# Will this change to a Trainium2 kernel pass its check?

The kernel runs 3 model parts in a row (llama1b, internvit, internlm) on the 8 cores of one Trainium2 chip. It is written with Tile and Bass and kept as a source tree under src/, which a build step joins into one file. The check builds it, runs it in the instruction-level simulator with the race detector on, and compares the outputs with a reference. The source before the change passes.

## The change

~~~diff
--- a/src/common/consts.py
+++ b/src/common/consts.py
@@ -18,9 +18,8 @@
     pool.mark(nc.gpsimd.memset(a.pick[:], 0.0))
     pool.settle()
     for place, value in ((a.kT[64:128], 0.0), (a.kT[64:65], 1.0), (a.qT[64:128], 0.0)):
-        e.at["pads"] = pool.mark(nc.gpsimd.memset(place, value))
+        e.at["pads"] = e.at["fills"] = pool.mark(nc.gpsimd.memset(place, value))
         pool.settle()
-    e.at["fills"] = pool.mark(nc.gpsimd.memset(a.own[:], 0.0))
 def bias_rows(e):
     nc, a, pool = e.nc, e.arena, e.pool
     e.at["half"] = pool.mark(nc.gpsimd.memset(a.half[:], -0.5))
--- a/src/common/env.py
+++ b/src/common/env.py
@@ -2,7 +2,7 @@
 from src.common.banks import Banks
 from src.common.exchange import Exchange
 from src.common.lanes import Gate, Lane
-from src.common.places import SLOTS
+from src.common.places import NOW
 from src.common.stream import Stream
 class Env:
     def __init__(self, tc, ins, outs):
@@ -14,7 +14,7 @@
         self.gates, self.at = [], {}
         self.arena = Arena(nc)
         self.banks = Banks(nc)
-        self.stream = Stream(self, self.arena.slots, SLOTS)
+        self.stream = Stream(self, self.arena.slots, NOW)
         self.exchange = Exchange(self)
     def gate(self, name, tensors):
         g = Gate(self.tc, name, tensors)
--- a/src/common/places.py
+++ b/src/common/places.py
@@ -1,9 +1,11 @@
 from math import prod
 from src.common.names import BF, F32
 SLOT, SLOTS = 8192, 12
+NOW = 10
 TOP = SLOT * SLOTS
 LATE = (TOP + 96448, TOP + 104640, TOP + 22048)
 PLAN = {
+    "hX": (SLOT * NOW, [128, 8, 768], BF),
     "ident": (TOP, [128, 128], BF),
     "mask": (TOP + 256, [128, 128], BF),
     "pick": (TOP + 512, [128, 208], BF),
@@ -34,6 +36,8 @@
     "hTA": (TOP + 22048, [128, 8, 768], BF),
     "silu": (TOP + 34336, [128, 2, 384], F32),
     "pT": (TOP + 37408, [128, 2, 6, 4, 128], BF),
+    "xnX": (TOP + 49696, [128, 2048], BF),
+    "hsX": (TOP + 53792, [128, 16, 3, 16], BF),
     "part": (TOP + 49696, [128, 3, 2048], BF),
     "recvA": (TOP + 61984, [128, 3, 2048], BF),
     "recvB": (TOP + 74272, [128, 3, 2048], BF),
--- a/src/common/stream.py
+++ b/src/common/stream.py
@@ -1,4 +1,4 @@
-SHARING = 29
+SHARING = 26
 class Stream:
     def __init__(self, e, tensors, now):
         self.e, self.tensors, self.gates = e, tensors, {}
--- a/src/common/vectors.py
+++ b/src/common/vectors.py
@@ -22,10 +22,10 @@
         e.at[name] = gate.raise_by(16)
 def load_biases(e):
     rows = e.arena.vecrows
-    e.act.wait(e.at["fills"])
+    e.sp.wait(e.at["fills"])
     gate = e.gate("biases", [rows])
     for name, (at, n) in BIASES.items():
-        e.nc.scalar.dma_start(out=rows[at : at + n, :], in_=e.ins[name][:].rearrange("(k p) -> k p", p=128)).then_inc(gate.sem, 16)
+        e.nc.sync.dma_start(out=rows[at : at + n, :], in_=e.ins[name][:].rearrange("(k p) -> k p", p=128)).then_inc(gate.sem, 16)
         e.at["bias_rows"] = gate.raise_by(16)
 def turn_biases(e):
     a, b = e.arena, e.banks.next(e.pe)
--- a/src/llama/config.py
+++ b/src/llama/config.py
@@ -1,4 +1,5 @@
 from src.common.config import Attention
 TILES, WIDTH = 6, 2048
+ROWS = (slice(0, 48), slice(64, 112))
 ATTENTION = Attention("1", 4, TILES, True, "adaa", q="qT", k="kT", v="v", p="pT", mix="mix", mixT="mixT", small="small", reads=1024, inv=16)
 
--- a/src/llama/front.py
+++ b/src/llama/front.py
@@ -3,7 +3,9 @@
 from src.common.names import AF
 from src.common.norm import inv_sqrt
 from src.common.turn import scaled, turn
+from src.llama import own
 from src.llama.config import TILES, WIDTH
+DIRECT = 3
 def factors(e, t):
     nc, a, act = e.nc, e.arena, e.act
     x, ss = e.stream.tensor(("x", t))[:, 0:WIDTH], a.small[:, t : t + 1]
@@ -30,25 +32,32 @@
 def project(e, t):
     queries(e, t)
     keys_values(e, t)
+def tokens(e, t, k):
+    if t < DIRECT:
+        return e.arena.xT[:, t % 2, k, :], e.at["xT", t, k // 8]
+    return own.turned(e, t, k), e.at["hX", "got"]
 def queries(e, t):
-    a, pe = e.arena, e.pe
+    pe = e.pe
     b, wq = e.banks.next(pe), view(e.stream.tensor("w_q"), [16, 256])
     for k in range(16):
-        pe.wait(e.at["xT", t, k // 8], e.stream.mark["w_q", k // 8])
-        e.nc.tensor.matmul(out=b.f[:, 0:256], lhsT=a.xT[:, t % 2, k, :], rhs=wq[:, k, :], start=k == 0, stop=k == 15)
+        x, ready = tokens(e, t, k)
+        pe.wait(ready, e.stream.mark["w_q", k // 8])
+        e.nc.tensor.matmul(out=b.f[:, 0:256], lhsT=x, rhs=wq[:, k, :], start=k == 0, stop=k == 15)
     e.at["q", t] = b
 def keys_values(e, t):
     nc, a, pe, act = e.nc, e.arena, e.pe, e.act
     b, wkv = e.at["q", t], view(e.stream.tensor("w_kv"), [2, 16, 64])
     pe.wait(e.stream.mark["w_kv"])
     for k in range(16):
-        ins = nc.tensor.matmul(out=b.f[:, 256:384], lhsT=a.xT[:, t % 2, k, :], rhs=wkv[:, :, k, :], start=k == 0, stop=k == 15)
+        ins = nc.tensor.matmul(out=b.f[:, 256:384], lhsT=tokens(e, t, k)[0], rhs=wkv[:, :, k, :], start=k == 0, stop=k == 15)
     e.at["qkv", t] = pe.mark(ins)
     if t == TILES - 1:
         e.stream.release("w_q", e.at["qkv", t])
         e.stream.release("w_kv", e.at["qkv", t])
-    act.wait(e.at["qkv", t], e.at["rs", t], e.at.get(("turned", t - 2)))
-    rs = a.small[:, 8 + t : 9 + t]
+        for slot in (10, 11):
+            e.stream.join(slot, e.at["qkv", t])
+    act.wait(e.at["qkv", t], e.at.get(("rs", t)), e.at.get(("turned", t - 2)))
+    rs = a.small[:, 8 + t : 9 + t] if t < DIRECT else 1.0
     e.at["qk", t] = act.mark(nc.scalar.activation(out=a.qk[:, t % 2], in_=b.f[:, 0:320], func=AF.Copy, scale=rs))
     b.free = e.at["v", t] = act.mark(nc.scalar.activation(out=a.v[:, t, 0, 0:64], in_=b.f[:, 320:384], func=AF.Copy, scale=rs))
 
--- a/src/llama/middle.py
+++ b/src/llama/middle.py
@@ -1,27 +1,18 @@
-from concourse import bass
 from src.common import rows, vectors
 from src.common.names import AF, AXIS, OP
 from src.common.norm import inv_sqrt, over_rms
 from src.common.turn import columns, scaled
-from src.llama.config import TILES, WIDTH
-ROWS = (slice(0, 48), slice(64, 112))
-def own(e, pid):
-    nc, a = e.nc, e.arena
-    gate = e.gate("own", [a.own])
+from src.llama.config import ROWS, WIDTH
+def clear(e):
     e.pool.wait(e.at["pick"], e.at["fills"])
     e.pool.settle()
-    e.at["x1_zero"] = e.pool.mark(nc.gpsimd.memset(a.x1[32:64, :], 0.0))
+    e.at["x1_zero"] = e.pool.mark(e.nc.gpsimd.memset(e.arena.x1[32:64, :], 0.0))
     e.pool.settle()
-    e.sp.wait(e.at["fills"])
-    for t in range(TILES):
-        r = rows.first_row(t)
-        nc.sync.dma_start(out=a.own[r : r + 16, :], in_=e.ins["llama1b_x"][bass.ds(pid * 16 + 128 * t, 16), :]).then_inc(gate.sem, 16)
-        e.at["own"] = gate.raise_by(16)
 def residual(e, half):
     nc, a, act, dve = e.nc, e.arena, e.act, e.dve
     rw, recv = ROWS[half], a.recvB if half else a.recvA
     e.pe.wait(e.at["pick"])
-    dve.wait(e.at["own"], e.at["pick"], e.at["x1_zero"])
+    dve.wait(e.at["own", half], e.at["pick"], e.at["x1_zero"])
     sq = a.small[rw, 40:44]
     cols = [slice(512 * q, 512 * q + 512) for q in range(4)]
     for q0 in (0, 2):
--- /dev/null
+++ b/src/llama/own.py
@@ -0,0 +1,34 @@
+from concourse import bass
+from src.common import vectors
+from src.common.names import AF, OP
+from src.common.norm import inv_sqrt, over_rms
+from src.common.rows import first_row
+from src.common.turn import columns
+from src.llama.config import ROWS, WIDTH
+def load(e, lane, pid, half):
+    a = e.arena
+    gate = e.gate(f"own{half}", [a.own])
+    for t in range(3 * half, 3 * half + 3):
+        r = first_row(t)
+        lane.eng.dma_start(out=a.own[r : r + 16, :], in_=e.ins["llama1b_x"][bass.ds(pid * 16 + 128 * t, 16), :]).then_inc(gate.sem, 16)
+        e.at["own", half] = gate.raise_by(16)
+def norm(e, _=0):
+    nc, a, act, rw = e.nc, e.arena, e.act, ROWS[1]
+    ss, rs = a.small[rw, 46:47], a.small[rw, 47:48]
+    act.wait(e.at["own", 1])
+    squared = act.mark(nc.scalar.activation(out=a.xnX[rw, :], in_=a.own[rw, :], func=AF.Square, accum_out=ss))
+    e.at["normedX"] = over_rms(e, a.own, a.xnX, rs, rw, 0, inv_sqrt(e, rs, ss, 1.0 / WIDTH, squared, rw))
+def spread(e, _=0):
+    nc, a, dve, g = e.nc, e.arena, e.dve, vectors.gain(e, "llama1b_g_a")
+    dve.wait(e.at["llama1b_g_a"])
+    def evacuate(b, k0, turned):
+        dve.wait(turned)
+        src = b.b[:].rearrange("p (k n) -> p k n", k=8)[:, :, 0:48].rearrange("p k (s i) -> p k s i", i=16)
+        gain = g[:, k0 : k0 + 8].unsqueeze(2).unsqueeze(3).broadcast_to([128, 8, 3, 16])
+        out = a.hsX[:, :, :, k0 : k0 + 8].rearrange("p i s k -> p k s i")
+        return dve.mark(nc.vector.tensor_tensor(out=out, in0=src, in1=gain, op=OP.mult))
+    last = columns(e, a.xnX, ROWS[1], 16, e.at["normedX"], evacuate)
+    e.exchange.send("hX", a.hX[:], a.hsX[:].rearrange("p i s k -> p (i s k)"), [a.hX, a.hsX], [last], repeat="R p f -> S p R f")
+def turned(e, t, k):
+    return e.arena.hX[:].rearrange("p r (i m) -> p (r i) m", i=16)[:, :, 16 * (t - 3) + k]
+
--- a/src/llama/plan.py
+++ b/src/llama/plan.py
@@ -1,4 +1,5 @@
 from src.common.stream import blocks, features, view
+FIRST = 5
 def loads(ins):
     w = lambda name: ins["llama1b_w_" + name]
     x = lambda t: (("x", t), lambda s: [(s[:, 0:2048], ins["llama1b_x"][128 * t : 128 * t + 128, :])])
@@ -7,7 +8,7 @@
         ("w_q", lambda s: [(view(s, [16, 256])[:, 8 * i : 8 * i + 8], features(w("q")[:, :], 16)[:, 8 * i : 8 * i + 8]) for i in range(2)]),
         x(1),
         ("w_kv", lambda s: [(view(s, [16, 64], 1024 * i), features(w(c)[:, :], 16)) for i, c in enumerate("kv")]),
-        *(x(t) for t in range(2, 6)),
+        x(2),
         ("w_o", lambda s: [(view(s, [2, 2048]), blocks(w("o")[:, :]))]),
     ]
     for j in range(0, 8, 2):
--- a/src/llama/rotary.py
+++ b/src/llama/rotary.py
@@ -1,10 +1,12 @@
 from src.common.names import OP
 from src.common.turn import turn
-def load(e, t):
-    gate = e.gate(f"trig{t}", [e.arena.trig])
+def load(e, lo, hi):
+    gate = e.gate(f"trig{lo}", [e.arena.trig])
     for i, name in enumerate(("cos", "sin")):
-        e.nc.scalar.dma_start(out=e.arena.trig[:, i, t], in_=e.ins["llama1b_" + name][128 * t : 128 * t + 128, :]).then_inc(gate.sem, 16)
-        e.at["trig", t] = gate.raise_by(16)
+        src = e.ins["llama1b_" + name][128 * lo : 128 * hi, :].rearrange("(t p) n -> p t n", p=128)
+        e.nc.sync.dma_start(out=e.arena.trig[:, i, lo:hi], in_=src).then_inc(gate.sem, 16)
+        done = gate.raise_by(16)
+    e.at.update({("trig", t): done for t in range(lo, hi)})
 def products(e, t):
     nc, a, dve, pool = e.nc, e.arena, e.dve, e.pool
     qk, ra, rb = a.qk[:, t % 2], a.rot_a, a.rot_b
--- a/src/llama/tail.py
+++ b/src/llama/tail.py
@@ -2,7 +2,7 @@
 from src.common.stream import view
 from src.common.matmul import share
 from src.common.names import OP
-from src.llama.middle import ROWS
+from src.llama.config import ROWS
 PIECE_PLACE = (("partL", 0), ("partL", 1), ("partR", 0), ("partR", 1), ("partL", 2), ("partL", 0), ("partL", 1))
 PIECE_SEND = ("r0", "r0", "r2", "r2", "r4", "r5", "r5")
 LEFT_SENDS = ((0, 2), (2, 4), (4, 5))
--- a/src/orders.py
+++ b/src/orders.py
@@ -1,6 +1,6 @@
 ATTENTION1 = """
-    f0 F0 q0 f1 F1 k0 R0 Q1 h0 H0 R1 F2 f2 F3 f3 S0 h1 Q2 D0 H1 F4 f4 M0 R2 Q3 h2 H2 S1 S2 D1 T0 M1 Q4 R3 D2 h3 H3 V0 M2 T1 X0 S3 D3 V1
-    T2 R4 W0 X1 V2 W1 X2 F5 f5 W2 h4 q5 H4 M3 k5 S4 R5 D4 T3 h5 V3 H5 M4 X3 A0 E0 w3 W3 B0 T4 S5 D5 V4 M5 X4 T5 W4 V5 X5 W5"""
+    F0 N0 q0 P0 f0 F1 k0 f1 R0 Q1 h0 H0 R1 F2 f2 S0 h1 Q2 D0 H1 M0 R2 S1 D1 T0 Q3 h2 H2 S2 M1 Q4 R3 D2 h3 H3 V0 M2 T1 X0 S3 D3 V1
+    T2 R4 W0 X1 V2 W1 X2 W2 h4 q5 H4 M3 k5 S4 R5 D4 T3 h5 V3 H5 M4 X3 A0 E0 w3 W3 B0 T4 S5 D5 V4 M5 X4 T5 W4 V5 X5 W5"""
 HIDDEN = "G0 G1 G2 A1 E1 G3 g4 B1 u4 G5 G6 G7 I0 I1 I2 I3 I4 I5 I6 I7"
 HAND_OVER = "L1 L2 L3 L4 L5 a0 n0 R0 p0 r2 a1 n1 r3 r4 p1 b0"
 LAYER2 = "r5 Q0 R3 Q1 v0 S0 D0 S1 S2"
--- a/src/schedule.py
+++ b/src/schedule.py
@@ -6,19 +6,17 @@
 from src.common.sections import section
 from src.internlm import plan as lm_plan
 from src.internvit import plan as iv_plan
-from src.llama import plan, rotary
-FIRST_LOADS = 13
+from src.llama import own, plan, rotary
 def start(e):
     loads = [*plan.loads(e.ins), *iv_plan.loads(e.ins), *lm_plan.loads(e.ins)]
-    e.stream.want(*loads[:FIRST_LOADS])
+    e.stream.want(*loads[: plan.FIRST])
+    rotary.load(e, 0, 3)
     vectors.load_gains(e, ["llama1b_g_a"], e.nc.scalar)
+    own.load(e, e.act, e.nc.scalar.partition_id(), 1)
     warm.start(e, 12)
-    rotary.load(e, 0)
     e.nc.scalar.preload_act_table_set(steps.EXP)
-    rotary.load(e, 1)
     consts.fill(e)
-    rotary.load(e, 2)
-    return loads[FIRST_LOADS:]
+    return loads[plan.FIRST :]
 def in_flight(*parts):
     return [way + part for way in ("got_", "sent_") for part in parts]
 def run(tc, ins, outs):
@@ -27,14 +25,14 @@
     e.y = rank0.buffers(nc, BF)
     queues = {mybir.EngineType.SP, mybir.EngineType.Activation}
     with tc.manual_schedule(engines=queues):
-        with section(e, "main", ["load32", "load33", "load34"]):
+        with section(e, "main", ["load29", "load30", "load31"]):
             held = start(e)
             pid = nc.sync.partition_id()
             steps.run_early(e, orders.ATTENTION1 + " " + orders.HIDDEN, pid, held)
             steps.run_late(e, orders.HAND_OVER)
             steps.run_late(e, orders.LAYER2)
         rank0.store(e, nc.sync, pid, "y0", (1, 6))
-        with section(e, "layer2", ["load36", *in_flight("y1a", "y1b")]):
+        with section(e, "layer2", ["load33", *in_flight("y1a", "y1b")]):
             steps.run_late(e, orders.LAYER2B)
         rank0.store(e, nc.sync, pid, "y0", (0, 6), rank0.RIGHT)
         rank0.store(e, nc.sync, pid, "y0", (0, 1))
--- a/src/steps.py
+++ b/src/steps.py
@@ -11,9 +11,9 @@
 from src.internvit import project as iv_project
 from src.internvit import tail as iv_tail
 from src.internvit import up as iv_up
-from src.llama import attention, front, hidden, middle, rotary, tail
+from src.llama import attention, front, hidden, middle, own, rotary, tail
 EARLY = {
-    "F": front.columns, "f": front.factors, "Q": front.project, "q": front.queries, "k": front.keys_values, "R": rotary.products,
+    "N": own.norm, "P": own.spread, "F": front.columns, "f": front.factors, "Q": front.project, "q": front.queries, "k": front.keys_values, "R": rotary.products,
     "h": rotary.sums, "H": rotary.heads, "S": attention.scores, "D": attention.maxima,
     "M": attention.max_rows, "T": attention.weights, "V": attention.values, "X": attention.columns, "W": attention.output,
     "A": middle.residual, "E": middle.scale, "B": middle.spread, "G": lambda e, j: hidden.run(e, 0, j), "I": lambda e, j: hidden.run(e, 1, j),
@@ -27,26 +27,31 @@
     "b": rank0.part, "w": warm.keep, "y": lm_front.norm, "z": lm_front.spread, "K": lm_up.run, "J": lm_down.run, "O": lm_tail.run,
 }
 EXP, GELU, SILU = "natural_log_exp_and_others", "gelu_apprx_tanh_and_others", "silu_and_others"
+def more(e, held, n, mark):
+    e.sp.wait(mark)
+    e.stream.want(*held[:n])
+    del held[:n]
 def after_early(e, step, pid, held):
-    if step == "F0":
-        for t in (3, 4, 5):
-            rotary.load(e, t)
-    elif step == "k0":
+    if step == "k0":
         consts.picker(e)
-    elif step == "F3":
+    elif step == "F2":
+        rotary.load(e, 3, 6)
         vectors.load_biases(e)
         vectors.load_gains(e, [n for n in vectors.GAINS if n != "llama1b_g_a"], e.nc.sync)
+        more(e, held, 3, e.at["hX", "got"])
     elif step == "Q2":
         consts.bias_rows(e)
     elif step == "W0":
-        middle.own(e, pid)
+        middle.clear(e)
+        own.load(e, e.sp, pid, 0)
         vectors.turn_biases(e)
-    if step == "B0":
+    elif step == "A0":
+        more(e, held, 2, e.at["o2", "got"])
+    elif step == "B0":
         attention.send(e, 3)
-    if step in ("B0", "B1"):
-        now = held[:4] if step == "B0" else held[4:]
-        e.sp.wait(e.at["h" + step[1], "got"])
-        e.stream.want(*now)
+        more(e, held, 4, e.at["h0", "got"])
+    elif step == "B1":
+        more(e, held, len(held), e.at["h1", "got"])
     elif step == "W5":
         through = [lane.last() for lane in (e.pe, e.act, e.dve, e.pool)]
         e.stream.join(12, *through)
~~~

## Review

The change moves own loading, adds an exchange hX and places tiles hX, xnX and hsX over existing offsets. Which tiles share those offsets in the placement table, and how is memory laid out?

~~~text
$ cat -n src/common/places.py | sed -n '1,80p'
1	from math import prod
2	from src.common.names import BF, F32
3	SLOT, SLOTS = 8192, 12
4	TOP = SLOT * SLOTS
5	LATE = (TOP + 96448, TOP + 104640, TOP + 22048)
6	PLAN = {
7	    "ident": (TOP, [128, 128], BF),
8	    "mask": (TOP + 256, [128, 128], BF),
9	    "pick": (TOP + 512, [128, 208], BF),
10	    "cols": (TOP + 928, [128, 8], F32),
11	    "gains": (TOP + 960, [128, 80], BF),
12	    "z": (TOP + 1312, [128, 2, 4, 65], BF),
13	    "small": (TOP + 2368, [128, 48], F32),
14	    "eps": (TOP + 2560, [128, 1], F32),
15	    "small2": (TOP + 112832, [128, 64], F32),
16	    "biased": (TOP + 113088, [128, 128], BF),
17	    "bias49": (TOP + 113344, [128, 32], BF),
18	    "half": (TOP + 113408, [128, 1], F32),
19	    "x1": (TOP + 2592, [128, 2048], F32),
20	    "own": (TOP + 10784, [128, 2048], BF),
21	    "y0": (TOP + 10784, [128, 2048], BF),
22	    "xn": (TOP + 14880, [128, 2048], BF),
23	    "junk": (TOP + 14880, [128, 2048], BF),
24	    "xn2": (TOP + 14880, [128, 1024], BF),
25	    "brow": (TOP + 16928, [33, 1024], BF),
26	    "hs": (TOP + 18976, [128, 2, 16, 48], BF),
27	    "vecrows": (TOP + 18976, [128, 128], BF),
28	    "hs2a": (TOP + 18976, [128, 8, 32], BF),
29	    "hs2b": (TOP + 19488, [128, 8, 48], BF),
30	    "hs3a": (TOP + 20256, [128, 8, 16], BF),
31	    "hs3b": (TOP + 20512, [128, 8, 64], BF),
32	    "hs4": (TOP + 21536, [128, 16, 16], BF),
33	    "blank": (TOP + 22048, [128, 512], BF),
34	    "hTA": (TOP + 22048, [128, 8, 768], BF),
35	    "silu": (TOP + 34336, [128, 2, 384], F32),
36	    "pT": (TOP + 37408, [128, 2, 6, 4, 128], BF),
37	    "part": (TOP + 49696, [128, 3, 2048], BF),
38	    "recvA": (TOP + 61984, [128, 3, 2048], BF),
39	    "recvB": (TOP + 74272, [128, 3, 2048], BF),
40	    "xT": (TOP + 86560, [128, 2, 16, 128], BF),
41	    "qkT": (TOP + 94752, [128, 5, 768], BF),
42	    "v": (TOP + 102432, [128, 6, 1, 65], BF),
43	    "qk": (TOP + 103232, [128, 2, 5, 64], F32),
44	    "rot_a": (TOP + 105792, [128, 5, 64], F32),
45	    "rot_b": (TOP + 107072, [128, 5, 64], F32),
46	    "turned": (TOP + 108352, [128, 2, 5, 64], BF),
47	    "trig": (TOP + 109632, [128, 3, 6, 32], BF),
48	    "mix": (TOP + 110784, [128, 2, 4, 64], BF),
49	    "mixT": (TOP + 111808, [128, 2, 2, 128], BF),
50	    "hTB": (TOP + 37408, [128, 8, 768], BF),
51	    "hid": (TOP + 49696, [128, 8, 768], BF),
52	    "partL": (TOP + 61984, [128, 5, 1024], BF),
53	    "recvL": (TOP + 72224, [128, 5, 1024], BF),
54	    "recvR": (TOP + 22048, [128, 7, 1024], BF),
55	    "flat": (TOP + 91680, [128, 1024], BF),
56	    "h2Ta": (TOP + 36384, [128, 8, 256], BF),
57	    "h2Tb": (TOP + 40480, [128, 8, 384], BF),
58	    "v2": (TOP + 46624, [128, 5, 2, 65], BF),
59	    "v2T": (TOP + 47936, [128, 640], BF),
60	    "mix2": (TOP + 47936, [128, 2, 2, 64], BF),
61	    "mix2T": (TOP + 48448, [128, 2, 1, 128], BF),
62	    "q2T": (TOP + 82464, [128, 2, 640], BF),
63	    "k2T": (TOP + 85024, [128, 2, 640], BF),
64	    "p2T": (TOP + 66080, [128, 2, 5, 2, 128], BF),
65	    "part2": (TOP + 36384, [128, 5, 1024], BF),
66	    "recv2": (TOP + 72224, [128, 5, 1024], BF),
67	    "wo2": (TOP + 87584, [128, 1024], BF),
68	    "partR": (TOP + 89632, [128, 2, 1024], BF),
69	    "x1b": (TOP + 87584, [128, 1024], F32),
70	    "h3Ta": (TOP + 93728, [128, 8, 128], BF),
71	    "h3Tb": (TOP + 36384, [128, 8, 512], BF),
72	    "hid2": (TOP + 82464, [128, 4, 640], BF),
73	    "recvM": (TOP + 46624, [128, 1, 1024], BF),
74	    "partM": (TOP + 61984, [128, 5, 1024], BF),
75	    "y1": (TOP + 91680, [128, 1024], BF),
76	    "h4T": (TOP + 49696, [128, 8, 256], BF),
77	    "recv4a": (TOP + 53792, [128, 8, 96], BF),
78	    "recv4b": (TOP + 55328, [128, 8, 96], BF),
79	    "y4": (TOP + 56864, [128, 128], BF),
80	    "part4a": (TOP + 57888, [128, 8, 96], BF),
~~~

The listing is the table before the change; the lines that the diff adds place hX at slots 10 and 11, and xnX and hsX on the bytes of part. Hazards: hX against slots 10 and 11, part against hsX, unfilled own, gate counts, and queue orders. How does the stream hand out slots and sharing?

~~~text
$ cat -n src/common/stream.py | sed -n '1,80p'
1	SHARING = 29
2	class Stream:
3	    def __init__(self, e, tensors, now):
4	        self.e, self.tensors, self.gates = e, tensors, {}
5	        self.queue, self.free, self.slot_of, self.mark, self.n = [], [(s, ()) for s in range(now)], {}, {}, 0
6	        self.touched = set()
7	    def want(self, *loads):
8	        self.queue += loads
9	        self.feed()
10	    def feed(self):
11	        e = self.e
12	        while self.queue and self.free:
13	            key, parts = self.queue.pop(0)
14	            s, marks = self.free.pop(0)
15	            self.n += 1
16	            e.sp.wait(*marks)
17	            if self.n > SHARING or s not in self.gates:
18	                self.gates[s] = e.gate(f"load{self.n:02d}", [self.tensors[s]])
19	            gate = self.gates[s]
20	            how = {} if key[0] == "x" or key in ("w_q", "w_kv", "w_o") else dict(max_dma_last_dim=2048)
21	            for i, (out, src) in enumerate(parts(self.tensors[s])):
22	                if i and key == "w_q":
23	                    gate = e.gate(f"load{self.n:02d}b", [self.tensors[s]])
24	                e.nc.sync.dma_start(out=out, in_=src, **how).then_inc(gate.sem, 16)
25	                self.mark[key] = self.mark[key, i] = gate.raise_by(16)
26	            self.slot_of[key] = s
27	            self.touched.add(s)
28	    def tensor(self, key):
29	        self.touched.add(self.slot_of[key])
30	        return self.tensors[self.slot_of[key]]
31	    def release(self, key, *marks):
32	        self.free.append((self.slot_of[key], marks))
33	        self.feed()
34	    def join(self, slot, *marks):
35	        self.free.append((slot, marks))
36	        self.feed()
37	def view(slot, shape, at=0):
38	    n = 1
39	    for s in shape:
40	        n *= s
41	    names = "abcd"[: len(shape)]
42	    return slot[:, at : at + n].rearrange(f"p ({' '.join(names)}) -> p {' '.join(names)}", **dict(zip(names, shape)))
43	def features(w, k):
44	    return w.rearrange("(p k) n -> p k n", k=k)
45	def blocks(w):
46	    return w.rearrange("(k p) n -> p k n", p=128)
~~~

How does the exchange send order its data, its gates and its receive counts?

~~~text
$ cat -n src/common/exchange.py | sed -n '1,80p'
1	from src.common.names import ALL
2	class Exchange:
3	    def __init__(self, e):
4	        self.e, self.first, self.sent = e, True, []
5	    def send(self, name, out, src, tensors, after, repeat=None, rearrange=None, **sizes):
6	        e = self.e
7	        got, sent = e.gate("got_" + name, tensors[:1]), e.gate("sent_" + name, tensors[1:])
8	        e.pool.wait(*after, *self.sent[:-3])
9	        extra = dict(bir_kernel_barrier=ALL) if self.first else {}
10	        self.first = False
11	        kind = dict(repeat=repeat) if repeat else dict(rearrange=rearrange)
12	        e.nc.gpsimd.remote_dma_broadcast_einops(out, src, remote_sem=got.sem, local_sem=sent.sem, sizes=sizes or None, **kind, **extra)
13	        e.at[name, "got"] = got.raise_by(16)
14	        e.at[name, "sent"] = sent.raise_by(e.nc.gpsimd.remote_dma_broadcast_local_sem_inc)
15	        self.sent.append(e.at[name, "sent"])
16	    def credit(self, name, buffers, after):
17	        e = self.e
18	        gate, said = e.gate("credit_" + name, []), e.gate("said_" + name, [])
19	        e.pool.wait(*after)
20	        word = e.nc.gpsimd.remote_sem_update_broadcast(gate.sem, said.sem, replica_group_size=8, release=buffers)
21	        e.at[name] = gate.raise_by(word.ins.remote_sem_inc())
22	        e.at[name, "sent"] = said.raise_by(word.ins.local_sem_inc())
~~~

Sends record their local completion, and a later send waits for all but the last three. hsX lies under row 1 of part (53792 is 49696 plus 4096). Who writes part, and does any wait cover the hX send?

~~~text
$ cat -n src/llama/attention.py | sed -n '1,80p'
1	from src.common import mix, softmax
2	from src.common.stream import view
3	from src.common.rows import BY_ROWS
4	from src.llama.config import ATTENTION as C
5	def scores(e, t):
6	    softmax.scores(e, C, t, [e.at["heads", t], e.at["mask"], e.at["pads"]])
7	def maxima(e, t):
8	    softmax.maxima(e, C, t)
9	def max_rows(e, t):
10	    softmax.max_rows(e, C, t)
11	def weights(e, t):
12	    softmax.weights(e, C, t)
13	def values(e, t):
14	    mix.values(e, C, t)
15	def columns(e, t):
16	    mix.columns(e, C, t)
17	def output(e, t):
18	    a = e.arena
19	    part = a.part[:, t % 3, :]
20	    mix.output(e, C, t, view(e.stream.tensor("w_o"), [2, 2048]), part, [e.stream.mark["w_o"]], [e.at.get((f"o{t - 3}", "sent"))])
21	    if t == C.tiles - 1:
22	        e.stream.release("w_o", e.at["1part", t, "pe"])
23	    if t != 3:
24	        send(e, t)
25	def send(e, t):
26	    a = e.arena
27	    dst = a.recvB if t > 2 else a.recvA
28	    after = [e.at["1part", t, q] for q in range(4)]
29	    e.exchange.send(f"o{t}", dst[:, t % 3 : t % 3 + 1, :], a.part[:, t % 3 : t % 3 + 1, :], [dst, a.part], after, **BY_ROWS)
~~~

What do columns and turn wait on?

~~~text
$ cat -n src/common/turn.py | sed -n '1,80p'
1	from src.common.names import OP
2	def turn(e, bank, pieces, width=128):
3	    for i, piece in enumerate(pieces):
4	        n = piece.shape[0]
5	        at = bank.b[0 : piece.free_size(), width * i : width * i + n]
6	        lo = piece.start_partition()
7	        ins = e.nc.tensor.transpose(out=at, in_=piece, identity=e.arena.ident[lo : lo + n, lo : lo + n])
8	    return e.pe.mark(ins)
9	def columns(e, src, rows, blocks, ready, evacuate):
10	    block = src[:, 0 : 128 * blocks].rearrange("p (f k) -> p k f", k=blocks)
11	    e.pe.wait(*ready)
12	    for k0 in range(0, blocks, 8):
13	        b = e.banks.next(e.pe)
14	        b.free = evacuate(b, k0, turn(e, b, [block[rows, k0 + k, :] for k in range(8)]))
15	    return b.free
16	def scaled(e, out, src, gain, bias=None):
17	    nc, dve = e.nc, e.dve
18	    n = out.shape[2]
19	    wide = lambda v: v.unsqueeze(2).broadcast_to([128, v.shape[1], n])
20	    read = dve.mark(nc.vector.tensor_tensor(out=out, in0=src, in1=wide(gain), op=OP.mult))
21	    if bias is None:
22	        return read, read
23	    dve.wait(read)
24	    return read, dve.mark(nc.vector.tensor_tensor(out=out, in0=out, in1=wide(bias), op=OP.add))
~~~

attention.py line 20 makes tiles 0 to 2 wait on no send, since o-3 to o-1 do not exist. Line 8 of exchange.py skips the last three sends. Which engine writes part row 1, after which waits?

~~~text
$ cat -n src/common/mix.py | sed -n '1,60p'
1	from src.common.matmul import share
2	from src.common.names import OP
3	from src.common.turn import turn
4	def values(e, c, t, ready=(), free=()):
5	    nc, a, pe, dve = e.nc, e.arena, e.pe, e.dve
6	    p, v, n = getattr(a, c.p), getattr(a, c.v), t + 1 if c.causal else c.tiles
7	    b = e.banks.next(pe)
8	    pe.wait(e.at[c.tag + "exp", t], *ready)
9	    for h in range(c.heads):
10	        for r in range(n):
11	            ins = nc.tensor.matmul(out=b.f[:, 65 * h : 65 * h + 65], lhsT=p[:, t % 2, r, h, :], rhs=v[:, r, h % v.shape[2], :], start=r == 0, stop=r == n - 1)
12	    e.at[c.tag + "values", t] = pe.mark(ins)
13	    o = b.f[:, 0 : 65 * c.heads].rearrange("p (h n) -> p h n", h=c.heads)
14	    at = c.inv + c.heads * (t % 2)
15	    inv = getattr(a, c.small)[:, at : at + c.heads].unsqueeze(2)
16	    dve.wait(e.at[c.tag + "values", t], e.at.get((c.tag + "mix", t - 2)))
17	    dve.wait(dve.mark(nc.vector.reciprocal(out=inv, in_=o[:, :, 64:65])), e.at.get((c.tag + "mixT", t - 2)), *free)
18	    halves, heads = (lambda x: x.rearrange("p (e j) n -> p e j n", e=2)), getattr(a, c.mix)[:, t % 2].rearrange("p (j e) n -> p e j n", e=2)
19	    b.free = e.at[c.tag + "mix", t] = dve.mark(nc.vector.tensor_tensor(out=heads, in0=halves(o[:, :, 0:64]), in1=halves(inv).broadcast_to([128, 2, c.heads // 2, 64]), op=OP.mult))
20	def columns(e, c, t):
21	    a, dve, mix, mixT = e.arena, e.dve, getattr(e.arena, c.mix), getattr(e.arena, c.mixT)
22	    b = e.banks.next(e.pe)
23	    e.pe.wait(e.at[c.tag + "mix", t])
24	    n = c.heads // 2
25	    e.at[c.tag + "mixT", t] = turn(e, b, [mix[:, t % 2, 2 * j : 2 * j + 2, :] for j in range(n)])
26	    dve.wait(e.at[c.tag + "mixT", t], e.at.get((c.tag + "part", t - 2, "pe")))
27	    b.free = e.at[c.tag + "mixed", t] = dve.mark(dve.copy(mixT[:, t % 2], b.b[:, 0 : 128 * n].rearrange("p (j n) -> p j n", j=n)))
28	def output(e, c, t, wo, part, ready=(), free=()):
29	    mixT = getattr(e.arena, c.mixT)
30	    e.pe.wait(e.at[c.tag + "mixed", t], *ready)
31	    for q, lane in enumerate(c.out_lanes):
32	        cols = slice(512 * q, 512 * q + 512)
33	        pairs = [(mixT[:, t % 2, j, :], wo[:, j, cols]) for j in range(c.heads // 2)]
34	        e.at[c.tag + "part", t, "pe"], e.at[c.tag + "part", t, q] = share(e, pairs, part[:, cols], e.act if lane == "a" else e.dve, free)
~~~

Where does the library define the broadcast and its two semaphores?

~~~text
$ grep -rnE 'def remote_dma_broadcast|local_sem' lib/concourse
(library or docs, not printed)
~~~

Does share wait on anything besides the matmul before it writes part?

~~~text
$ cat -n src/common/matmul.py | sed -n '1,40p'
1	from src.common.names import AF
2	def chain(e, out, pairs, start=True, stop=True):
3	    last = len(pairs) - 1
4	    for i, (lhsT, rhs, *marks) in enumerate(pairs):
5	        e.pe.wait(*marks)
6	        ins = e.nc.tensor.matmul(out=out, lhsT=lhsT, rhs=rhs, start=start and i == 0, stop=stop and i == last)
7	    return e.pe.mark(ins)
8	def share(e, pairs, dst, lane, free=()):
9	    rows = dst.shape[0]
10	    b = e.banks.next(e.pe)
11	    done = chain(e, b.f[0:rows, 0 : dst.shape[1]], pairs)
12	    lane.wait(done, *free)
13	    b.free = lane.mark(lane.copy(dst, b.f[0:rows, 0 : dst.shape[1]]))
14	    return done, b.free
15	def product(e, gate, up, silu, out, view, free_silu=(), free_out=()):
16	    nc, act, dve = e.nc, e.act, e.dve
17	    (bg, mg), (bu, mu) = gate, up
18	    act.wait(mg, *free_silu)
19	    bg.free = act.mark(nc.scalar.activation(out=silu, in_=bg.f[:, 0:384], func=AF.Silu))
20	    dve.wait(mu, bg.free, *free_out)
21	    bu.free = dve.mark(nc.vector.tensor_mul(out=out, in0=view(bu.f[:, 0:384]), in1=view(silu)))
22	    return bu.free
~~~

Which lines use own, y0 or part, so that an unfilled row could be read?

~~~text
$ grep -rnE '\.own\b|\.y0\b|"y0"|"own"|\.vecrows|at\["fills"\]|\.part\b|\.hTA|ROWS' src
src/llama/tail.py:5:from src.llama.middle import ROWS
src/llama/tail.py:20:    e.exchange.send(f"l{i}", a.recvL[:, lo:hi, :], a.partL[:, lo:hi, :], [a.recvL, a.partL], [e.at["left", hi, q] for q in range(2)], **rows.BY_ROWS)
src/llama/tail.py:25:        e.at["y0 clear"] = e.pool.mark(e.nc.gpsimd.memset(e.arena.y0[lo : lo + 32, 0:1024], 0.0))
src/llama/tail.py:28:    nc, a, dve, rw = e.nc, e.arena, e.dve, ROWS[half]
src/llama/tail.py:35:        b.free = e.at["y0", half, q] = dve.mark(nc.vector.tensor_tensor(out=a.y0[rw, cols[q]], in0=b.f[rows.home(rw, q), :], in1=a.x1[rw, cols[q]], op=OP.add))
src/llama/tail.py:49:    e.exchange.send(f"r{lo}", a.recvR[:, lo:hi, :], part[:, s : s + hi - lo, :], [a.recvR, part], after, **rows.BY_ROWS)
src/llama/tail.py:52:    rw, side = (slice(0, 16), *ROWS)[i], min(i, 1)
src/llama/tail.py:60:        b.free = e.at["y0 right", i] = dve.mark(nc.vector.tensor_tensor(out=a.y0[rw, out], in0=b.f[rows.home(rw, q), :], in1=a.x1[rw, out], op=OP.add))
src/llama/attention.py:3:from src.common.rows import BY_ROWS
src/llama/attention.py:19:    part = a.part[:, t % 3, :]
src/llama/attention.py:29:    e.exchange.send(f"o{t}", dst[:, t % 3 : t % 3 + 1, :], a.part[:, t % 3 : t % 3 + 1, :], [dst, a.part], after, **BY_ROWS)
src/llama/middle.py:7:ROWS = (slice(0, 48), slice(64, 112))
src/llama/middle.py:10:    gate = e.gate("own", [a.own])
src/llama/middle.py:11:    e.pool.wait(e.at["pick"], e.at["fills"])
src/llama/middle.py:15:    e.sp.wait(e.at["fills"])
src/llama/middle.py:18:        nc.sync.dma_start(out=a.own[r : r + 16, :], in_=e.ins["llama1b_x"][bass.ds(pid * 16 + 128 * t, 16), :]).then_inc(gate.sem, 16)
src/llama/middle.py:19:        e.at["own"] = gate.raise_by(16)
src/llama/middle.py:22:    rw, recv = ROWS[half], a.recvB if half else a.recvA
src/llama/middle.py:24:    dve.wait(e.at["own"], e.at["pick"], e.at["x1_zero"])
src/llama/middle.py:34:            b.free = dve.mark(nc.vector.tensor_tensor(out=a.x1[rw, cols[q]], in0=b.f[rows.home(rw, i), :], in1=a.own[rw, cols[q]], op=OP.add))
src/llama/middle.py:41:    rw = ROWS[half]
src/llama/middle.py:50:    last = columns(e, a.xn, ROWS[half], 16, e.at["normed1", half], evacuate)
src/llama/middle.py:52:    dst = a.hTB if half else a.hTA
src/llama/hidden.py:4:    hT, at, key = e.arena.hTB if half else e.arena.hTA, (j % 2) * 128, ("w_" + c, j - j % 2)
src/internvit/down.py:3:from src.common.rows import BY_ROWS
src/internvit/down.py:18:    e.exchange.send(f"m{lo}", recv[:, at : at + hi - lo, :], a.partM[:, s : s + hi - lo, :], [recv, a.partM], after, **BY_ROWS)
src/internvit/config.py:5:HALF_ROWS = (slice(0, 48), slice(64, 112))
src/internvit/tail.py:10:    marks = rows.gather(e, *((b, q, todo(q), (a.bias49, a.y0[:, cols[q]])) for q, b in enumerate(banks)))
src/internvit/front.py:3:from src.internvit.config import HALF_ROWS
src/internvit/front.py:5:    rw = HALF_ROWS[half]
src/internvit/front.py:6:    halves = [(e.arena.y0[rw, 512 * q : 512 * q + 512], e.at["y0", half, q]) for q in range(2)]
src/internvit/front.py:7:    e.at["normed2", half] = layer_norm(e, halves, rw, (512, 256), [e.at["columns", 1], e.at["y0", half, 1]])
src/internvit/front.py:9:    a, rw = e.arena, HALF_ROWS[half]
src/internvit/fold.py:26:    gate = e.gate("bias rows", [a.y0, a.brow])
src/internvit/fold.py:29:        e.nc.scalar.dma_start(out=a.y0[48 + i : 49 + i, 0:1024], in_=a.brow[32 * i : 32 * i + 1, :]).then_inc(gate.sem, 16)
src/internvit/attention.py:2:from src.common.rows import BY_ROWS
src/internvit/attention.py:21:    e.exchange.send(f"o2{lo}", a.recv2[:, lo:hi, :], a.part2[:, lo:hi, :], [a.recv2, a.part2], after, **BY_ROWS)
src/internvit/middle.py:4:ROWS = (slice(0, 32), slice(0, 112))
src/internvit/middle.py:7:    a, rw, banks = e.arena, ROWS[i], [e.banks.next(e.pe) for _ in range(2)]
src/internvit/middle.py:12:    marks = rows.gather(e, *((b, flip(q), pieces(q), (a.biased, a.y0[:, cols[q]])) for q, b in enumerate(banks)))
(72 lines in all)
~~~

share in matmul.py lines 12 and 13 waits on the matmul and free, and free is empty for tiles 0 to 2. The library grep pointed to race_detector.pyi lines 102 and 225. How does the detector retire a send's source reads?

~~~text
$ cat -n lib/concourse/race_detector.pyi | sed -n '85,164p'
(library or docs, not printed)
~~~

Which column ranges of y0, which lies on own, are read by the InternViT gathers, and which rows and columns does tail.clear fill?

~~~text
$ grep -rnE 'cols = |lo in|y0\[|for lo' src
src/llama/tail.py:23:    for lo in (32, 96):
src/llama/tail.py:25:        e.at["y0 clear"] = e.pool.mark(e.nc.gpsimd.memset(e.arena.y0[lo : lo + 32, 0:1024], 0.0))
src/llama/tail.py:30:    banks, cols = [e.banks.next(e.pe) for _ in range(2)], [slice(512 * q, 512 * q + 512) for q in range(2)]
src/llama/tail.py:35:        b.free = e.at["y0", half, q] = dve.mark(nc.vector.tensor_tensor(out=a.y0[rw, cols[q]], in0=b.f[rows.home(rw, q), :], in1=a.x1[rw, cols[q]], op=OP.add))
src/llama/tail.py:60:        b.free = e.at["y0 right", i] = dve.mark(nc.vector.tensor_tensor(out=a.y0[rw, out], in0=b.f[rows.home(rw, q), :], in1=a.x1[rw, out], op=OP.add))
src/llama/middle.py:26:    cols = [slice(512 * q, 512 * q + 512) for q in range(4)]
src/internvit/down.py:11:        cols = slice(512 * q, 512 * q + 512)
src/internvit/tail.py:7:    banks, cols = [e.banks.next(pe) for _ in range(2)], [slice(512 * q, 512 * q + 512) for q in range(2)]
src/internvit/tail.py:10:    marks = rows.gather(e, *((b, q, todo(q), (a.bias49, a.y0[:, cols[q]])) for q, b in enumerate(banks)))
src/internvit/spread.py:13:            marks = [scaled(e, out[:, ks, :], rows[:, ks, lo:hi], g[:, ks], b[:, ks]) for lo, hi, out in takes]
src/internvit/front.py:6:    halves = [(e.arena.y0[rw, 512 * q : 512 * q + 512], e.at["y0", half, q]) for q in range(2)]
src/internvit/fold.py:29:        e.nc.scalar.dma_start(out=a.y0[48 + i : 49 + i, 0:1024], in_=a.brow[32 * i : 32 * i + 1, :]).then_inc(gate.sem, 16)
src/internvit/middle.py:8:    cols = [slice(512 * q, 512 * q + 512) for q in range(2)]
src/internvit/middle.py:12:    marks = rows.gather(e, *((b, flip(q), pieces(q), (a.biased, a.y0[:, cols[q]])) for q, b in enumerate(banks)))
src/internlm/front.py:11:        cols = slice(512 * q, 512 * q + 512)
src/common/mix.py:32:        cols = slice(512 * q, 512 * q + 512)
src/common/rank0.py:26:    for lo, hi, cols in blocks:
~~~

The library grep pointed to bass_interp.py line 1549 on retiring a send by its local semaphore. What keeps a send's source bytes busy there?

~~~text
$ cat -n lib/concourse/bass_interp.py | sed -n '1530,1585p'
(library or docs, not printed)
~~~

The interpreter lines speak of a send's access to another core's memory: where no semaphore on that core announces it, the sender's local_sem retires it once it has its group's full count. The y0 grep showed reads and clearing over columns 0 to 1024 alone in the two InternViT gathers, so own's lost memset opens no seen read. Does the check report the unguarded write of part over hsX?

## Verdict

1. The change adds the send hX with source hsX at TOP+53792, 1536 bytes. part starts at TOP+49696 with 4096-byte rows, so row 1 starts exactly on hsX.
2. Before, nothing was sent from these bytes ahead of the o sends, so attention.py line 20 needed only ("o(t-3)","sent"), which is None for t = 0 to 2.
3. Now W1 writes part row 1 through share (matmul.py 12-13), on Activation and Vector by "adaa", after its matmul alone. PE waits for hX "got" at Q3, which announces arrivals here, not the end of this core's reads of hsX for the others. No new line waits for ("hX","sent"). Pool's implicit wait, sent[:-3] in exchange.py 8, covers hX first at the fifth send, h0 at B0, after W1 and W2. The first o "got" waits come at A0.
4. Closed: xnX under row 0 (PE transposes it in P0, before W0's matmul); hX in slots 10 and 11 (NOW = 10, joined on the last qkv mark); own (rows 0-47 and 64-111 used; y0 cleared by tail.py 25); distinct gates own0, own1, trig0, trig3; SP waits for hX got only after the first five loads, and w_o follows before W0.
5. Open: detector internals and late load numbering were not fully read. The largest risk is step 3, which should fire as a write during an unretired send read.

Forecast: data race.

## The check

~~~text
tile_stack_llama1b_internvit_internlm.py: 51 modules, 1528 lines
E   concourse.bass_interp.WorkerRaceCondition: Worker process crashed during simulation: 1 (exit code 1), 2 (exit code 1), 3 (exit code 1), 4 (exit code 1), 5 (exit code 1), 6 (exit code 1), 7 (exit code 1), 8 (exit code 1)
E   Worker 1 raised bass_rust.RaceCondition: Single-core race (core 0)
E   WRITE(timed_kernel/part_142) without proper synchronization with prior op READ(timed_kernel/hsX_141) that updates sent_hX to 16, but this WRITE only waited on sent_hX >= 0. The prior op reads the source of core 0's remote-DMA group 0: 5 of 8 directions arrived; core 0 semaphore 115: arrival value 2, this WRITE is ordered after 16; core 2 semaphore 115: arrival value 4, this WRITE is ordered after 0; core 4 semaphore 115: arrival value 4, this WRITE is ordered after 0; core 6 semaphore 115: arrival value 4, this WRITE is ordered after 0; core 7 semaphore 115: arrival value 4, this WRITE is ordered after 0 (semaphore values counted in increments since the start of the program).
E   Prior Instruction I-326 :  PL RemoteDMABroadcastHostgenTriggerAnt out=[dt.bfloat16@timed_kernel/hX_109_set:[[6144, 128], [1, 6144]]] in=[dt.bfloat16@timed_kernel/hsX_141_set:[[768, 128], [1, 768]]] contiguous_bytes=1536 remote_sem=115 remote_sem_name=got_hX local_sem_update=SyncUpdate(sync_type='semaphore', id=116, ant_name='sent_hX', update_mode='sem-add-imm', update_value=16, update_reg=None) src_stride_d=0 src_stride_i=262144 src_stride_j=0 dst_stride_s=1536 dst_stride_i=262144 dst_stride_j=0 dim_i=128 dim_j=1 dst_shared=False cce=0 cce_dtype=0 replica_group_size=8 port_peer_only=False  layer=timed_kernel
E   Current Instruction I-859 : ACT TensorCopy wait:S[pe]>=48 out=[dt.bfloat16@timed_kernel/part_142_set+2048:[[6144, 128], [1, 512]]] in=[dt.float32@banks_set+3584:[[4096, 128], [1, 512]]]  update:S[act]++1 layer=timed_kernel
E   Prior READ AP: PhysicalAccessPattern(ap=[[768, 128], [1, 768]], offset=0, dtype=dt.bfloat16, dynamic_ap_info=None, memref='timed_kernel/hsX_141', memsetref='timed_kernel/hsX_141_set', shape_register=None, bass_ap=None)
E   Current WRITE AP: PhysicalAccessPattern(ap=[[6144, 128], [1, 512]], offset=2048, dtype=dt.bfloat16, dynamic_ap_info=None, memref='timed_kernel/part_142', memsetref='timed_kernel/part_142_set', shape_register=None, bass_ap=None)
E   Shadow view of prior READ:185
E   Shadow view of current WRITE:567
E   Prior Instruction Traceback:
E     File "test_sim_stack_llama1b_internvit_internlm.py", line 1161, in test_tile_stack_llama1b_internvit_internlm
E       _rtest()
E     File "test_sim_stack_llama1b_internvit_internlm.py", line 867, in test_tile_stack_llama1b_internvit_internlm
E       _ret = tile_stack_llama1b_internvit_internlm_kernel(tc, ins, outs)
E     File "src/main.py:6, in tile_stack_llama1b_internvit_internlm_kernel
E       schedule__run(tc, ins, outs)
E     File "src/schedule.py:31, in schedule__run
E       steps__run_early(e, orders__ATTENTION1 + " " + orders__HIDDEN, pid, held)
E     File "src/steps.py:100, in steps__run_early
E       steps__EARLY[step[0]](e, int(step[1]))
E     File "src/llama/own.py:31, in llama_own__spread
E       e.exchange.send("hX", a.hX[:], a.hsX[:].rearrange("p i s k -> p (i s k)"), [a.hX, a.hsX], [last], repeat="R p f -> S p R f")
E     File "src/common/exchange.py:12, in send
E       e.nc.gpsimd.remote_dma_broadcast_einops(out, src, remote_sem=got.sem, local_sem=sent.sem, sizes=sizes or None, **kind, **extra)
E     File "concourse/bass.py", line 830, in remote_dma_broadcast_einops
E   Current Instruction Traceback:
E     File "test_sim_stack_llama1b_internvit_internlm.py", line 1161, in test_tile_stack_llama1b_internvit_internlm
E       _rtest()
E     File "test_sim_stack_llama1b_internvit_internlm.py", line 867, in test_tile_stack_llama1b_internvit_internlm
E       _ret = tile_stack_llama1b_internvit_internlm_kernel(tc, ins, outs)
E     File "src/main.py:6, in tile_stack_llama1b_internvit_internlm_kernel
E       schedule__run(tc, ins, outs)
E     File "src/schedule.py:31, in schedule__run
E       steps__run_early(e, orders__ATTENTION1 + " " + orders__HIDDEN, pid, held)
E     File "src/steps.py:100, in steps__run_early
E       steps__EARLY[step[0]](e, int(step[1]))
E     File "src/llama/attention.py:20, in llama_attention__output
E       common_mix__output(e, llama_config__ATTENTION, t, common_stream__view(e.stream.tensor("w_o"), [2, 2048]), part, [e.stream.mark["w_o"]], [e.at.get((f"o{t - 3}", "sent"))])
E     File "src/common/mix.py:34, in common_mix__output
...
E     File "src/common/lanes.py:18, in copy
E       return (self.eng.copy if self.name == "act" else self.eng.tensor_copy)(out=out, in_=in_)
E   caused by RuntimeError: in instruction I-859: OpDebugInfo(OpDebugInfoData { op_name: None, tensorizer_id: None, filename: Some("tile_stack_llama1b_internvit_internlm.py"), lineno: Some(196), bass_funcname: Some("common_lanes__Lane.copy"), kernel_name: Some("test_tile_stack_llama1b_internvit_internlm:timed_kernel"), 
E   (The other workers' errors are in this exception's `raised`, and on stderr.)
1 failed
~~~

## Finding the cause

The check reports the race of step 3: the write of part at element offset 2048, which is row 1, meets the unfinished hX send's read of hsX. Does a wait on hX sent before W1's copies cure it?

The message names the Activation copy into part at element offset 2048 (row 1, written by W1) against the read of hsX by the hX send. That write is ordered only after sent_hX 0, while the send ends at 16, and 5 of 8 directions had arrived. The added line in places.py puts hsX at TOP+53792, which is part's TOP+49696 plus 4096, so row 1 covers it. attention.py line 20 passes as free only ("o(t-3)","sent"), which is None for t = 1, so share's lane waits on the matmul alone. PE's wait for hX got does not show that this core's deliveries to the other cores are done. The change set this off by adding the tile and the send without a wait for its local end.

~~~diff
--- a/src/llama/attention.py
+++ b/src/llama/attention.py
@@ -17,7 +17,8 @@
 def output(e, t):
     a = e.arena
     part = a.part[:, t % 3, :]
-    mix.output(e, C, t, view(e.stream.tensor("w_o"), [2, 2048]), part, [e.stream.mark["w_o"]], [e.at.get((f"o{t - 3}", "sent"))])
+    sent = "hX" if t == 1 else f"o{t - 3}"
+    mix.output(e, C, t, view(e.stream.tensor("w_o"), [2, 2048]), part, [e.stream.mark["w_o"]], [e.at.get((sent, "sent"))])
     if t == C.tiles - 1:
         e.stream.release("w_o", e.at["1part", t, "pe"])
     if t != 3:
~~~

Activation and Vector wait for sent_hX at 16 before each copies into row 1 of part, so this race should be gone. The send needs nothing from W1, so no cycle should arise. The check likely passes; the late load gates were not fully traced and are the remaining risk.

~~~text
tile_stack_llama1b_internvit_internlm.py: 51 modules, 1529 lines
Relative error of output 0 in the simulator: 4.124e-03
Relative error of output 1 in the simulator: 5.459e-03
Relative error of output 2 in the simulator: 6.619e-03
1 passed
~~~

## Why

The change's places.py lays hsX at TOP+53792, where row 1 of part begins (TOP+49696 plus 4096), and own.py sends hX from hsX. For t = 1, line 20 of src/llama/attention.py found no "sent" mark, so the copies of W1 into part waited on the matmul alone. The race detector reported Activation's write to part against the send's read of hsX: 5 of 8 directions had arrived, and the write was ordered after sent_hX 0 instead of 16. The patch that passed only made the W1 copies wait for the hX "sent" mark, which bears this out.

In these runs, copying into a row of part whose bytes an earlier send reads held where the copying engine first waited for that send's "sent" mark, and failed where it waited on its matmul alone.

Read before the verdict: src/common/places.py:1-80, src/common/stream.py:1-80, src/common/exchange.py:1-80, src/llama/attention.py:1-80, src/common/turn.py:1-80, src/common/mix.py:1-60, src/common/matmul.py:1-40, lib/concourse/race_detector.pyi:85-164, lib/concourse/bass_interp.py:1530-1585.
